# Will this change to a Trainium2 kernel pass its check?

The kernel runs 3 model parts in a row (gemma270, modernb, openelm) on the 8 cores of one Trainium2 chip. It is written with Tile and Bass and kept as a source tree under src/, which a build step joins into one file. The check builds it, runs it in the instruction-level simulator with the race detector on, and compares the outputs with a reference. The source before the change passes.

## The change

~~~diff
--- a/src/ahead.py
+++ b/src/ahead.py
@@ -1,18 +1,16 @@
-from src.common import gains, matrices
+from src.common import gains
 from src.common.order import Section
 from src.modernb import enter
 from src.modernb.config import HALO, OWN
 from src.openelm import cache
-def loads(k, weights):
+def small(k, *left):
     queue = k.nc.gpsimd
-    with Section(k, "after_weights") as s:
-        s.pool(queue.keepalive_nop([queue.lower_ap(weights[:])]))
-        s.ends(pool=[weights])
-    matrices.load(k, queue)
+    with Section(k, "left") as s:
+        queue.clobber_nop([queue.lower_ap(t[:]) for t in left])
+        s.pool(queue.keepalive_nop([queue.lower_ap(k.c.ones[:])]))
+        s.ends(pool=[*left, k.c.ones])
     enter.small(k, queue, queue.partition_id())
     cache.small(k, queue)
-def masks(k):
-    matrices.build(k)
     enter.mask(k)
 def constants(k):
     bank = k.arena.bank
--- a/src/common/flow.py
+++ b/src/common/flow.py
@@ -80,7 +80,7 @@
             for block, w in words.items():
                 found = set(np.unique(memory.words(memory.writer, block)[np.ix_(groups, w)]).tolist()) - {-1}
                 for other in (self.ops[n] for n in found):
-                    if other.lane != lane or (not out and lane != "pe"):
+                    if other.lane != lane or lane != "pe":
                         needs[other.lane] = max(needs.get(other.lane, -1), other.at)
                 if out:
                     for other in LANES:
--- a/src/common/matrices.py
+++ b/src/common/matrices.py
@@ -1,19 +1,18 @@
-from src.common import tables
-from src.common.arena import F32, P
-from src.common.order import Section
+from concourse import mybir
+from src.common.arena import P
+ALU = mybir.AluOpType
 class Matrices:
     def __init__(self, k):
         put = k.arena.shelf["const"].put
-        self.raw = k.arena.shelf["side"].put("c_square", [P, 4 * P], F32)
         self.block, self.turn, self.swap, self.fold = (put("c_" + n, [P, P]) for n in ("block", "turn", "swap", "fold"))
-def load(k, queue):
-    with Section(k, "matrices", alone=True) as s:
-        s.load(queue.dma_start(k.sq.raw[:], k.nc.inline_tensor(tables.square(), name="t_square")[:, :]))
-        s.ends(load=[k.sq.raw])
 def build(k):
-    nc, m = k.nc, k.sq
-    with Section(k, "matrices_cast") as s:
-        for i, dst in enumerate((m.block, m.turn, m.swap, m.fold)):
-            s.pool(nc.gpsimd.tensor_copy(dst[:], m.raw[:, P * i : P * i + P]))
-        s.ends(pool=[m.raw, m.block, m.turn, m.swap, m.fold])
+    nc, m, eye = k.nc.vector, k.sq, k.c.eye
+    for dst in (m.block, m.turn, m.swap):
+        nc.memset(dst[:], 0.0)
+    for lo in (0, 64):
+        nc.memset(m.block[lo : lo + 64, lo : lo + 64], 1.0)
+        nc.tensor_copy(m.swap[lo : lo + 64, 64 - lo : 128 - lo], eye[lo : lo + 64, lo : lo + 64])
+        nc.tensor_copy(m.turn[lo : lo + 32, lo + 32 : lo + 64], eye[lo : lo + 32, lo : lo + 32])
+        nc.tensor_scalar(m.turn[lo + 32 : lo + 64, lo : lo + 32], eye[lo + 32 : lo + 64, lo + 32 : lo + 64], -1.0, None, ALU.mult)
+    nc.tensor_tensor(m.fold[:], m.swap[:], eye[:], ALU.add)
 
--- a/src/common/tables.py
+++ b/src/common/tables.py
@@ -1,29 +1,14 @@
 import numpy as np
 FLOOR = -(2.0**100)
-def square():
-    n = np.arange(128)
-    block = (n[:, None] // 64 == n[None, :] // 64) * 1.0
-    turn = np.zeros((128, 128))
-    low = n[n % 64 < 32]
-    turn[low + 32, low] = -1.0
-    turn[low, low + 32] = 1.0
-    swap = np.eye(128)[(n + 64) % 128]
-    return np.concatenate([block, turn, swap, swap + np.eye(128)], axis=1).astype(np.float32)
 def gemma_keys():
     c, r, p = np.meshgrid(np.arange(2), np.arange(8), np.arange(16), indexing="ij")
     return (128 * c + 16 * (p // 2) + 2 * r + p % 2).reshape(1, 256).astype(np.float32)
 def gemma_rows():
     r, h, a = np.meshgrid(np.arange(8), np.arange(4), np.arange(32), indexing="ij")
     return (16 * (a // 2) + 2 * r + a % 2).reshape(8, 128).astype(np.float32)
-def modernb_keys():
-    own = np.arange(64.0)
-    return np.concatenate([own - 64, own + 64, own]).reshape(1, 192).astype(np.float32)
-def modernb_rows():
-    return np.tile(np.arange(64.0), 2).reshape(128, 1).astype(np.float32)
 def modernb_ends():
-    out = np.zeros((8, 192))
-    out[0, 0:64] = FLOOR
-    out[7, 64:128] = FLOOR
+    out = np.zeros((8, 2))
+    out[0, 0] = out[7, 1] = FLOOR
     return out.astype(np.float32)
 def openelm_pick():
     return np.eye(24)[:, 7::8].astype(np.float32)
--- a/src/gemma/order.py
+++ b/src/gemma/order.py
@@ -1,6 +1,6 @@
 from functools import partial
 from src import ahead
-from src.common import consts, gains
+from src.common import consts, gains, matrices
 from src.common.flow import Flow
 from src.common.pulse import beat
 from src.gemma import attn, gate, kv, load, norm, proj, query
@@ -23,6 +23,7 @@
     pl, bank = k.g, k.arena.bank
     consts.build(k)
     with Flow(k, "g_enter"):
+        matrices.build(k)
         beat(k, 6, 5, 4)
         for i, g in enumerate((pl.norm, pl.knorm, pl.qnorm)):
             gains.turn(k, g, bank[(2, 5, 7)[i]])
@@ -54,9 +55,7 @@
     send(k, l, b)
     k.stream.send(after=[b.ks, b.vs])
     if l == 0:
-        ahead.loads(k, w.down)
-    else:
-        ahead.masks(k)
+        ahead.small(k, b.ks, b.vs)
     with Flow(k, f"g{l}_attend"):
         query.project(k, l, b, w)
         attend(k, l, a, b, w)
--- a/src/modernb/enter.py
+++ b/src/modernb/enter.py
@@ -6,28 +6,29 @@
 ALU = mybir.AluOpType
 def small(k, queue, pid):
     nc, pl = k.nc, k.m
-    keys, rows, ends = (nc.inline_tensor(t, name=n) for t, n in ((tables.modernb_keys(), "t_mkeys"), (tables.modernb_rows(), "t_mrows"), (tables.modernb_ends(), "t_mends")))
+    ends = nc.inline_tensor(tables.modernb_ends(), name="t_mends")
     with Section(k, "m_small", alone=True) as s:
         for i, name in enumerate(("modernb_cos", "modernb_sin")):
             for dst, block in ((pl.turns[OWN], pid), (pl.turns[HALO][:64], (pid + 7) % 8), (pl.turns[HALO][64:], (pid + 1) % 8)):
                 s.load(queue.dma_start(dst[:, i, :32], k.ins[name][bass.ds(block * 64, 64), :]))
         gains.load(k, s, pl.norm, queue)
         gains.load(k, s, pl.norm2, queue)
-        s.load(queue.dma_start(pl.places[:, :ALL], keys[0:1, :].broadcast_to([128, ALL])))
-        s.load(queue.dma_start(pl.places[:, ALL : 2 * ALL], ends[bass.ds(pid, 1), :].broadcast_to([128, ALL])))
-        s.load(queue.dma_start(pl.places[:, 2 * ALL :], rows[:, :]))
-        s.ends(load=[*pl.turns.values(), pl.norm.raw, pl.norm2.raw, pl.places])
+        s.load(queue.dma_start(pl.ends[:], ends[bass.ds(pid, 1), :].broadcast_to([128, 2])))
+        s.ends(load=[*pl.turns.values(), pl.norm.raw, pl.norm2.raw, pl.ends])
 def mask(k):
-    nc, pl = k.nc, k.m
-    gap, end, own = pl.places[:, :ALL], pl.places[:, ALL : 2 * ALL], pl.places[:, 2 * ALL :]
+    nc, pl = k.nc.gpsimd, k.m
     with Section(k, "m_mask") as s:
-        nc.gpsimd.memset(pl.odd[:], 0.0)
-        nc.gpsimd.memset(pl.q[:], 0.0)
-        s.wait(nc.gpsimd, s.pool(nc.gpsimd.tensor_scalar(gap, gap, own, None, ALU.subtract)))
-        s.wait(nc.gpsimd, s.pool(nc.gpsimd.tensor_tensor(gap, gap, gap, ALU.mult)))
-        s.wait(nc.gpsimd, s.pool(nc.gpsimd.tensor_scalar(gap, gap, 64.0**2, tables.FLOOR, ALU.is_gt, ALU.mult)))
-        s.pool(nc.gpsimd.tensor_tensor(pl.band[:], gap, end, ALU.add))
-        s.ends(pool=[pl.odd, pl.q, pl.places, pl.band])
+        nc.memset(pl.odd[:], 0.0)
+        nc.memset(pl.q[:], 0.0)
+        s.wait(nc, s.pool(nc.memset(pl.band[:], 0.0)))
+        for lo in (0, 64):
+            for i, sign in enumerate((1, -1)):
+                part = pl.band[lo : lo + 64, 64 * i : 64 * i + 64]
+                s.wait(nc, s.pool(nc.affine_select(part, part, [[sign, 64]], ALU.is_ge, tables.FLOOR, base=0, channel_multiplier=-sign)))
+        for i in range(2):
+            part = pl.band[:, 64 * i : 64 * i + 64]
+            s.pool(nc.tensor_scalar(part, part, pl.ends[:, i : i + 1], None, ALU.add))
+        s.ends(pool=[pl.odd, pl.q, pl.ends, pl.band])
 def angles(k, n, bank):
     nc, pl, c, rows, at = k.nc, k.m, k.c, k.m.turns[n], HALO if n == OWN else 0
     copy = nc.scalar.copy if n == OWN else nc.vector.tensor_copy
--- a/src/modernb/plan.py
+++ b/src/modernb/plan.py
@@ -14,7 +14,7 @@
         self.cos, self.sin = side("m_cos", [P, ALL]), side("m_sin", [P, ALL])
         self.q = side("m_q", [P, PAIRS, P])
         self.band = const("m_band", [P, ALL])
-        self.places = side("m_places", [P, 2 * ALL + 1], F32)
+        self.ends = side("m_ends", [P, 2], F32)
         self.norm = Gains(k, "m_norm", ["modernb_g_a"], D, CH, 0.0, 1.0, "cache")
         self.norm2 = Gains(k, "m_norm2", ["modernb_g_m"], D, CH, 0.0, D**0.5, "cache")
         self.stat = {OWN: work("m_stat_own", [OWN, 16], F32), HALO: work("m_stat_halo", [HALO, 16], F32)}
~~~

## Review

The change drops the weights wait in src/ahead.py, builds matrices on the vector engine, and changes a condition in src/common/flow.py. Which needs does Flow add ahead of the condition near line 83?

~~~text
$ cat -n src/common/flow.py | sed -n '1,80p'
1	import numpy as np
2	from src.common.arena import WIDTH
3	QUEUES = {"tensor": "pe", "scalar": "act", "vector": "dve", "gpsimd": "pool"}
4	LANES = list(QUEUES.values())
5	class Op:
6	    def __init__(self, lane, at, engine, method, args, kwargs):
7	        self.lane, self.at, self.engine, self.method, self.args, self.kwargs = lane, at, engine, method, args, kwargs
8	        self.waits, self.marked, self.value, self.tensors, self.known = [], False, 0, {}, None
9	class Queue:
10	    def __init__(self, flow, lane, engine):
11	        self.flow, self.lane, self.engine = flow, lane, engine
12	    def __getattr__(self, method):
13	        return lambda *args, **kwargs: self.flow.add(self.lane, self.engine, method, args, kwargs)
14	class Recorder:
15	    def __init__(self, flow, nc):
16	        self.nc = nc
17	        for queue, lane in QUEUES.items():
18	            setattr(self, queue, Queue(flow, lane, getattr(nc, queue)))
19	    def __getattr__(self, name):
20	        return getattr(self.nc, name)
21	class Memory:
22	    def __init__(self):
23	        self.writer = {}
24	        self.reader = {}
25	        self.bank = {}
26	    def words(self, table, key):
27	        if key not in table:
28	            table[key] = np.full((4, 512), -1, np.int32)
29	        return table[key]
30	class Flow:
31	    def __init__(self, k, name):
32	        self.k, self.name = k, name
33	        self.ops, self.order, self.memory = [], {lane: [] for lane in LANES}, Memory()
34	        self.known = {lane: dict.fromkeys(LANES, -1) for lane in LANES}
35	    def __enter__(self):
36	        assert not self.k.flow, "a flow is open"
37	        self.nc, self.k.flow = Recorder(self, self.k.nc), self
38	        return self
39	    def __exit__(self, *error):
40	        self.k.flow = None
41	        if not error[0]:
42	            self.issue()
43	    def place(self, ap):
44	        where = self.k.arena.where.get(ap.tensor.name)
45	        assert where, f"{ap.tensor.name} has no place in the arena"
46	        space, base, size = where
47	        width = WIDTH[ap.dtype]
48	        row = size // width
49	        (step, count), *dims = ap.ap
50	        first, at = divmod(ap.offset, row)
51	        last = first + (step // row) * (count - 1) if count > 1 else first
52	        groups = list(range(first // 32, last // 32 + 1))
53	        at = np.array([at])
54	        for step, count in dims:
55	            at = np.unique((at[:, None] + step * np.arange(count if step else 1)[None, :]).ravel())
56	        words = (base + at * width) // 2
57	        if space == "psum":
58	            return groups, sorted({int(w) // 1024 for w in words})
59	        if width == 4:
60	            words = np.concatenate([words, words + 1])
61	        return groups, {int(b): words[words // 512 == b] % 512 for b in np.unique(words // 512)}
62	    def add(self, lane, engine, method, args, kwargs):
63	        op = Op(lane, len(self.order[lane]), engine, method, args, kwargs)
64	        number, memory = len(self.ops), self.memory
65	        self.ops.append(op)
66	        self.order[lane].append(op)
67	        named = [(i == 0, a) for i, a in enumerate(args)] + [(n in ("out", "accum_out"), a) for n, a in kwargs.items()]
68	        operands = [(out, a) for out, a in named if hasattr(a, "tensor") and hasattr(a, "ap")]
69	        needs, placed = {}, []
70	        for out, a in operands:
71	            op.tensors[a.tensor.name] = a.tensor
72	            groups, words = self.place(a)
73	            placed.append((out, groups, words))
74	            if isinstance(words, list):
75	                for other in LANES:
76	                    if other != lane:
77	                        last = max(memory.bank.get((b, g, other), -1) for b in words for g in groups)
78	                        needs[other] = max(needs.get(other, -1), last)
79	                continue
80	            for block, w in words.items():
~~~

Lines 62-80 show that add gathers needs per lane over operands of an op, with PSUM banks excluding the own lane; the condition itself stands below. Which same-lane needs do lines 80-150 keep for writes and reads, and how are waits issued?

~~~text
$ cat -n src/common/flow.py | sed -n '80,150p'
80	            for block, w in words.items():
81	                found = set(np.unique(memory.words(memory.writer, block)[np.ix_(groups, w)]).tolist()) - {-1}
82	                for other in (self.ops[n] for n in found):
83	                    if other.lane != lane or (not out and lane != "pe"):
84	                        needs[other.lane] = max(needs.get(other.lane, -1), other.at)
85	                if out:
86	                    for other in LANES:
87	                        if other != lane and (block, other) in memory.reader:
88	                            last = int(memory.reader[block, other][np.ix_(groups, w)].max())
89	                            needs[other] = max(needs.get(other, -1), last)
90	        self.wait(op, {other: at for other, at in needs.items() if at > self.known[lane][other]})
91	        for out, groups, words in placed:
92	            if isinstance(words, list):
93	                memory.bank.update({(b, g, lane): op.at for b in words for g in groups})
94	                continue
95	            for block, w in words.items():
96	                table = memory.words(memory.writer, block) if out else memory.words(memory.reader, (block, lane))
97	                table[np.ix_(groups, w)] = number if out else op.at
98	        return op
99	    def wait(self, op, needs):
100	        known = self.known[op.lane]
101	        wanted = {other: self.order[other][at] for other, at in needs.items()}
102	        for other, last in wanted.items():
103	            if not any(o != other and w.known[other] >= last.at for o, w in wanted.items()):
104	                last.marked = True
105	                op.waits.append(last)
106	        for last in wanted.values():
107	            for lane in LANES:
108	                known[lane] = max(known[lane], last.known[lane])
109	        op.known = dict(known) | {op.lane: op.at}
110	    def issue(self):
111	        sems, table, last = self.k.lanes.next(), {}, {}
112	        for op in self.ops:
113	            last.update({(op.lane, name): op for name in op.tensors})
114	        for op in last.values():
115	            op.marked = True
116	        for lane in LANES:
117	            for i, op in enumerate(op for op in self.order[lane] if op.marked):
118	                op.value = i + 1
119	        with self.k.tc.tile_critical(name=self.name, done=table):
120	            for op in self.ops:
121	                for other in op.waits:
122	                    op.engine.wait_ge(sems[other.lane], other.value)
123	                inst = getattr(op.engine, op.method)(*op.args, **op.kwargs)
124	                if op.marked:
125	                    inst.then_inc(sems[op.lane], 1)
126	            for (lane, name), op in last.items():
127	                table.setdefault((sems[lane], op.value), []).append(op.tensors[name][:])
~~~

Lines 83-84 with the new condition add a same-lane wait for a write after a write on act, dve and pool, and drop none. Remaining hazards: the removed wait on w.down, side-shelf offsets, the untraced first matrices ops, mask values, the band order on gpsimd. In src/gemma/order.py, what stands ahead of and behind ahead.loads and ahead.masks on the engines?

~~~text
$ cat -n src/gemma/order.py | sed -n '1,80p'
1	from functools import partial
2	from src import ahead
3	from src.common import consts, gains
4	from src.common.flow import Flow
5	from src.common.pulse import beat
6	from src.gemma import attn, gate, kv, load, norm, proj, query
7	from src.gemma.config import A, B, DOWN, ENTER, GROUPS, OUT
8	from src.modernb import enter as hand
9	def start(k):
10	    nc, pl = k.nc, k.g
11	    pid = nc.scalar.partition_id()
12	    load.small(k, nc.sync, pl.norm)
13	    load.small(k, nc.sync, pl.knorm, pl.qnorm)
14	    nc.scalar.preload_act_table_set("natural_log_exp_and_others")
15	    for t in pl.tok.values():
16	        load.rows(k, t, nc.scalar, pid)
17	        load.turns(k, t, nc.scalar, pid)
18	    k.stream.send(3)
19	    k.pid = nc.sync.partition_id()
20	    load.key_places(k, nc.sync)
21	    load.row_places(k, nc.sync, k.pid)
22	def enter(k):
23	    pl, bank = k.g, k.arena.bank
24	    consts.build(k)
25	    with Flow(k, "g_enter"):
26	        beat(k, 6, 5, 4)
27	        for i, g in enumerate((pl.norm, pl.knorm, pl.qnorm)):
28	            gains.turn(k, g, bank[(2, 5, 7)[i]])
29	        load.enter(k, pl.tok[A])
30	        beat(k, 6, 2, 4)
31	        norm.gained(k, pl.tok[A], pl.norm[0])
32	        norm.root(k, pl.tok[A], (ENTER[A][2], 0))
33	        norm.pre(k, pl.tok[A])
34	        beat(k, 6, 2, 4)
35	def layer(k, l):
36	    pl, w = k.g, k.gw[l]
37	    a, b = (pl.tok[g] for g in GROUPS)
38	    if l == 0:
39	        with Flow(k, "g0_keys"):
40	            load.angles(k, a)
41	            kv.make(k, l, a, w)
42	            load.enter(k, b)
43	        send(k, l, a)
44	        load.mask(k)
45	    with Flow(k, f"g{l}_ask"):
46	        norm.gained(k, b, pl.norm[l])
47	        norm.root(k, b, ((ENTER[B][2], 0), DOWN[B][2])[l])
48	        norm.pre(k, b)
49	        query.project(k, l, a, w)
50	        list(query.turn(k, a))
51	        if l == 0:
52	            load.angles(k, b)
53	        kv.make(k, l, b, w)
54	    send(k, l, b)
55	    k.stream.send(after=[b.ks, b.vs])
56	    if l == 0:
57	        ahead.loads(k, w.down)
58	    else:
59	        ahead.masks(k)
60	    with Flow(k, f"g{l}_attend"):
61	        query.project(k, l, b, w)
62	        attend(k, l, a, b, w)
63	        gated(k, l, a, b, w)
64	        down(k, l, a, b, w)
65	    k.stream.free(w.k, w.v, w.q, w.o, *w.gate, *w.up, w.down)
66	    if l == 0:
67	        k.stream.send(2)
68	        send(k, 1, a)
69	    else:
70	        k.stream.send(4, ahead=2)
71	def gated(k, l, a, b, w):
72	    nc, pl = k.nc, k.g
73	    norm.weigh(k, b, OUT[B][0], pl.norm[2 + l])
74	    gate.multiply(k, a, w, 0, False)
75	    norm.root(k, b, OUT[B][1])
76	    norm.post(k, b)
77	    norm.gained(k, b, pl.norm[4 + l])
78	    gate.multiply(k, a, w, 0, True)
79	    gate.multiply(k, a, w, 1, False)
80	    norm.root(k, b, OUT[B][2])
~~~

Lines 56-59 of src/gemma/order.py show masks ran at l of 1, while the new small also runs enter.mask at l of 0; this is the heavy hazard: m.odd, m.q, band may lie over memory still used in layer 0. How does the arena place the side shelf?

~~~text
$ cat -n src/common/arena.py | sed -n '1,60p'
1	from math import prod
2	from concourse import mybir
3	F32, BF16 = mybir.dt.float32, mybir.dt.bfloat16
4	WIDTH = {F32: 4, BF16: 2}
5	P = 128
6	MAP = {
7	    "const": (0, 4 * 1024),
8	    "wire": (4 * 1024, 32 * 1024),
9	    "work": (36 * 1024, 44 * 1024),
10	    "side": (80 * 1024, 18 * 1024),
11	    "cache": (98 * 1024, 10 * 1024),
12	    "ring": (108 * 1024, 99 * 1024 + 512),
13	}
14	PSUM = (2, 3, 1, 1, 1)
15	class Shelf:
16	    def __init__(self, arena, name):
17	        self.arena, self.name = arena, name
18	        first, size = MAP[name]
19	        self.first, self.at, self.end = arena.base + first, arena.base + first, arena.base + first + size
20	    def reopen(self):
21	        self.at = self.first
22	    def put(self, name, shape, dtype=BF16):
23	        size = WIDTH[dtype]
24	        for n in shape[1:]:
25	            size *= n
26	        here = self.at
27	        self.at = here + (size + 31) // 32 * 32
28	        assert self.at <= self.end, f"shelf {self.name} is full at {name}: {self.at - self.end} bytes over"
29	        return self.arena.at(name, shape, dtype, here)
30	class Arena:
31	    def __init__(self, nc):
32	        self.nc = nc
33	        total = max(first + size for first, size in MAP.values())
34	        self.base = (nc.sbuf_base + 63) // 64 * 64
35	        nc.alloc_sbuf_tensor("slab", [P, self.base - nc.sbuf_base + total], mybir.dt.uint8)
36	        self.shelf = {name: Shelf(self, name) for name in MAP}
37	        self.bank = []
38	        self.where = {}
39	        for size in PSUM:
40	            tensor = nc.alloc_psum_tensor(f"psum{len(self.bank)}", [P, 512 * size], F32)
41	            self.where[tensor.name] = "psum", 2048 * len(self.bank), 2048 * size
42	            self.bank += [Bank(tensor, i) for i in range(size)]
43	    def at(self, name, shape, dtype, offset):
44	        tensor = self.nc.alloc_sbuf_tensor_at(name, list(shape), dtype, offset=offset)
45	        self.where[tensor.name] = "sbuf", offset, prod(shape[1:]) * WIDTH[dtype]
46	        return tensor
47	class Bank:
48	    def __init__(self, psum, i):
49	        self.psum, self.first = psum, 512 * i
50	    def __getitem__(self, _):
51	        return self.psum[:]
52	def wide(bank, dims, at=0):
53	    return cut(bank.psum[:, bank.first + at :], dims)
54	def spread(k, rows, chunks, banks):
55	    count, n = chunks.shape[1:]
56	    for i, (bank, copy) in enumerate(zip(banks, (k.nc.vector.tensor_copy, k.nc.scalar.copy))):
57	        flat = wide(k.arena.bank[bank], [count, 64])[:n]
58	        for c in range(count):
59	            k.nc.tensor.matmul(flat[:, c, :], chunks[:, c, :], k.c.eye[:, 64 * i : 64 * i + 64], start=True, stop=True)
60	        part = rows[:, 64 * count * i : 64 * count * i + 64 * count]
~~~

The order in which plans are built and the shelves are reopened decides the overlaps. Which lines of src/ call reopen, build Matrices or plans, or put tensors on the side, const or cache shelves?

~~~text
$ grep -rnE 'reopen|Matrices\(|Plan\(|"cache"|"const"|"side"|self\.nc|def __init__\(self, k|\.sq\b' src
src/modernb/plan.py:6:    def __init__(self, k):
src/modernb/plan.py:7:        k.arena.shelf["work"].reopen()
src/modernb/plan.py:8:        work, side, const, wire = (k.arena.shelf[n].put for n in ("work", "side", "const", "wire"))
src/modernb/plan.py:18:        self.norm = Gains(k, "m_norm", ["modernb_g_a"], D, CH, 0.0, 1.0, "cache")
src/modernb/plan.py:19:        self.norm2 = Gains(k, "m_norm2", ["modernb_g_m"], D, CH, 0.0, D**0.5, "cache")
src/modernb/plan.py:33:        self.c, self.sq = work("m_c", [P, CH, OWN], F32), work("m_sq", [P, CH, OWN])
src/modernb/plan.py:42:    def __init__(self, k):
src/modernb/out.py:24:        rooted = norms.root(k, s, pl.rs[:], squared, c.eps(D, EPS), norms.squares(k, s, squared, pl.c[:], pl.sq[:], [centered]))
src/modernb/out.py:31:            pe=[w.o, pl.mix, pl.xb, pl.sq, c.ones, by, bm, bs],
src/modernb/out.py:33:            act=[pl.c, pl.sq, pl.rs, c.epsilon, bs],
src/gemma/proj.py:22:            s.act(nc.scalar.activation(t.sq[:], y, ACT.Square))
src/gemma/proj.py:23:        lanes = {"act": [bank, t.sq]} if chunks[-1] == CH - 1 else {}
src/gemma/norm.py:12:        norms.root(k, s, t.rs[:], total, k.c.eps(D, EPS), norms.sums(k, s, total, t.sq))
src/gemma/norm.py:20:    k.nc.scalar.activation(t.sq[:], t.x[:], ACT.Square)
src/gemma/plan.py:6:    def __init__(self, k, g):
src/gemma/plan.py:25:        self.sq = work("g_sq" + s, [P, CH, n])
src/gemma/plan.py:30:        self.out = shelf.arena.shelf["side"].put("g_rows" + s, [n, D])
src/gemma/plan.py:42:    def __init__(self, k):
src/gemma/plan.py:43:        work, wire, const = (k.arena.shelf[n].put for n in ("work", "wire", "const"))
src/gemma/plan.py:60:        self.places = k.arena.shelf["side"].put("g_places", [P, 256], F32)
src/gemma/plan.py:61:        self.place = k.arena.shelf["side"].put("g_place", [P, 1], F32)
src/gemma/plan.py:66:    def __init__(self, k, layer):
src/common/arena.py:7:    "const": (0, 4 * 1024),
src/common/arena.py:10:    "side": (80 * 1024, 18 * 1024),
src/common/arena.py:11:    "cache": (98 * 1024, 10 * 1024),
src/common/arena.py:20:    def reopen(self):
src/common/arena.py:32:        self.nc = nc
src/common/arena.py:44:        tensor = self.nc.alloc_sbuf_tensor_at(name, list(shape), dtype, offset=offset)
src/common/flow.py:16:        self.nc = nc
src/common/flow.py:20:        return getattr(self.nc, name)
src/common/flow.py:31:    def __init__(self, k, name):
src/common/flow.py:37:        self.nc, self.k.flow = Recorder(self, self.k.nc), self
src/common/gains.py:6:    def __init__(self, k, name, names, width, each, add, times, shelf="side"):
src/common/gains.py:11:        self.cols = k.arena.shelf["const"].put(f"{name}_cols", [P, self.chunks, self.rows], F32)
src/common/stream.py:12:    def __init__(self, k):
src/common/stream.py:20:            self.shelf.reopen()
src/common/order.py:11:    def __init__(self, k, name, alone=False):
src/common/consts.py:7:    def __init__(self, k):
src/common/consts.py:8:        put = k.arena.shelf["const"].put
src/common/matrices.py:5:    def __init__(self, k):
(68 lines in all)
~~~

No line read reopens side, so on it the tensors follow one another. The build order and the nc property are not yet shown. What do the lines of src/main.py hold?

~~~text
$ grep -rnE . src/main.py
1:from src.schedule import run
2:def input_shard_spec():
3:    cores = ("core_a", "core_b", "hbm")
4:    return {
5:        "openelm_k_past": (cores, None, None, None),
6:        "openelm_v_past": (cores, None, None, None),
7:        "openelm_w_gate": (None, cores),
8:        "openelm_w_up": (None, cores),
9:        "openelm_w_down": (cores, None),
10:    }
11:def tile_stack_gemma270_modernb_openelm_kernel(tc, ins, outs):
12:    run(tc, ins, outs)
~~~

The dtype, size and writer of c.eye and c.ones decide whether the new matrices come out right. What does src/common/consts.py build, and in which section?

~~~text
$ cat -n src/common/consts.py | sed -n '1,60p'
1	from concourse import mybir
2	from src.common.arena import F32, P
3	from src.common.order import Section
4	ALU = mybir.AluOpType
5	EPSILONS = [1e-5, 640 * 1e-6, 256 * 1e-6, 768 * 1e-5, 768 * 1e-6, 1536 * 1e-6, 64 * 1e-6]
6	class Consts:
7	    def __init__(self, k):
8	        put = k.arena.shelf["const"].put
9	        self.eye = put("c_eye", [P, P])
10	        self.ones = put("c_ones", [P, P])
11	        self.epsilon = put("c_eps", [P, len(EPSILONS)], F32)
12	    def ident(self, n=P):
13	        return self.eye[:n, :n]
14	    def eps(self, width, eps):
15	        at = EPSILONS.index(width * eps)
16	        return self.epsilon[:, at : at + 1]
17	def build(k):
18	    nc, c = k.nc, k.c
19	    with Section(k, "consts") as s:
20	        ones = s.pool(nc.gpsimd.memset(c.ones[:], 1.0))
21	        s.wait(nc.gpsimd, ones)
22	        nc.gpsimd.affine_select(c.eye[:], c.ones[:], [[-1, P]], ALU.is_equal, 0.0, base=0, channel_multiplier=1)
23	        for i, eps in enumerate(EPSILONS):
24	            last = nc.gpsimd.memset(c.epsilon[:, i : i + 1], eps)
25	        s.pool(last)
26	        s.ends(pool=[c.ones, c.eye, c.epsilon])
~~~

The call stream.send(after=[b.ks, b.vs]) stands directly ahead of the changed call. Which queue carries the weight loads, and how does after order them?

~~~text
$ cat -n src/common/stream.py | sed -n '1,80p'
1	from src.common.arena import BF16
2	RING, PIECE, AHEAD = 10, 2560, 3
3	class Load:
4	    def __init__(self, tensor, dst, src, span):
5	        self.tensor, self.dst, self.src, self.span, self.sem = tensor, dst, src, span, None
6	        count, parts = dst.shape[1:3]
7	        size = (span.stop - span.start) // count
8	        step, cut = max(1, PIECE // size), -(-size // PIECE)
9	        cuts = [slice(parts * i // cut, parts * (i + 1) // cut) for i in range(cut)]
10	        self.pieces = [(slice(i, min(i + step, count)), part) for i in range(0, count, step) for part in cuts]
11	class Stream:
12	    def __init__(self, k):
13	        self.k, self.shelf, self.loads, self.sent, self.turn, self.live = k, k.arena.shelf["ring"], [], 0, 0, {}
14	        self.sems = [k.tc.alloc_semaphore(f"stream{i}") for i in range(RING)]
15	    def plan(self, name, shape, src, rows=slice(None), view=None):
16	        size = 2
17	        for n in shape[1:]:
18	            size *= n
19	        if self.shelf.at + size > self.shelf.end:
20	            self.shelf.reopen()
21	        first = self.shelf.at
22	        tensor = self.shelf.put(name, shape, BF16)
23	        self.loads.append(Load(tensor, view(tensor[:]) if view else tensor[rows], src, range(first, self.shelf.at)))
24	        return tensor
25	    def ready(self, most, pieces):
26	        out = []
27	        for load in self.loads[self.sent : self.sent + (most or len(self.loads))]:
28	            held = [other for name, other in self.live.items() if name != load.tensor.name]
29	            if any(load.span.start < other.stop and other.start < load.span.stop for other in held):
30	                break
31	            self.live[load.tensor.name] = load.span
32	            while load.pieces and len(out) != pieces:
33	                out.append((load, load.pieces.pop(0)))
34	            if load.pieces:
35	                break
36	            self.sent += 1
37	        return out
38	    def next(self):
39	        self.turn += 1
40	        return self.sems[self.turn % RING]
41	    def send(self, most=None, after=(), pieces=None, ahead=AHEAD):
42	        nc, table, count, last, sent = self.k.nc, {}, {}, {}, []
43	        todo = self.ready(most, pieces)
44	        if not todo:
45	            return
46	        with self.k.tc.tile_critical(name=f"stream{self.turn}", done=table):
47	            if after:
48	                nc.sync.clobber_nop([nc.sync.lower_ap(t[:]) for t in after])
49	            for load, piece in todo:
50	                if not sent or sent[-1] is not load:
51	                    sent.append(load)
52	                    started = 0
53	                if started == ahead and len(sent) > 1:
54	                    nc.sync.wait_ge(*last[sent[-2]])
55	                started += 1
56	                sem = load.sem = load.sem or self.next()
57	                count[sem.name] = count.get(sem.name, 0) + 16
58	                nc.sync.dma_start(load.dst[:, *piece], load.src[:, *piece]).then_inc(sem, 16)
59	                last[load] = sem, count[sem.name]
60	            table |= {point: [load.tensor[:]] for load, point in last.items()}
61	            table[last[sent[0]]].extend(t[:] for t in after)
62	    def hold(self, *tensors):
63	        sem, nc = self.next(), self.k.nc
64	        with self.k.tc.tile_critical(name="hold", done={(sem, 1): [t[:] for t in tensors]}):
65	            nc.sync.keepalive_nop([nc.sync.lower_ap(t[:]) for t in tensors]).then_inc(sem, 1)
66	    def end(self):
67	        assert self.sent == len(self.loads), f"not loaded: {[load.tensor.name for load in self.loads[self.sent :]]}"
68	    def free(self, *tensors):
69	        for tensor in tensors:
70	            del self.live[tensor.name]
71	def packed(matrix, rows=128):
72	    return matrix.rearrange("(p c) n -> p c n", p=rows)
73	def blocks(matrix, rows=128):
74	    return matrix.rearrange("(c p) n -> p c n", p=rows)
75	def groups(matrix, each, rows=128):
76	    return matrix.rearrange("(c p e) n -> p c e n", p=rows, e=each)
77	def grouped(each):
78	    return lambda t: t.rearrange("p (c e) n -> p c e n", e=each)
~~~

What does src/schedule.py hold?

~~~text
$ grep -rnE . src/schedule.py
1:from src.common import exchange
2:from src.gemma import order as gemma
3:from src.kernel import Kernel, destinations
4:from src.modernb import order as modernb
5:from src.openelm import order as openelm
6:def run(tc, ins, outs):
7:    with tc.manual_schedule():
8:        k = Kernel(tc, ins, outs)
9:        with exchange.open_all(tc, destinations(k)) as collective:
10:            k.x = exchange.Exchange(collective)
11:            gemma.start(k)
12:            gemma.enter(k)
13:            for l in range(2):
14:                gemma.layer(k, l)
15:            modernb.layer(k)
16:            openelm.layer(k)
~~~

src/schedule.py lines 11-16 give the order: gemma layers 0 and 1, then modernb. The partition origin of affine_select remains open. Which lines in the engine pages of docs describe it, or the channel multiplier?

~~~text
$ grep -rnE '[Aa]ffine.?[Ss]elect|channel_multiplier|start partition|first partition' docs/trainium-docs/engines
(library or docs, not printed)
~~~

Whether k.nc records inside g_enter, and in which order the plans are placed, is open. What does src/kernel.py hold?

~~~text
$ grep -rnE . src/kernel.py
1:from src.common import consts, matrices
2:from src.common.arena import Arena
3:from src.common.order import Lanes
4:from src.common.stream import Stream
5:from src.gemma import plan
6:from src.gemma.config import GROUPS
7:from src.modernb import plan as m_plan
8:from src.openelm import plan as e_plan
9:class Kernel:
10:    def __init__(self, tc, ins, outs):
11:        self.tc, self.ins, self.outs, self.flow = tc, ins, outs, None
12:        self.arena, self.lanes = Arena(tc.nc), Lanes(tc)
13:        self.stream = Stream(self)
14:        self.c, self.sq = consts.Consts(self), matrices.Matrices(self)
15:        self.turn64 = self.sq.turn
16:        self.g = plan.Plan(self)
17:        self.gw = [plan.Weights(self, l) for l in range(2)]
18:        self.m, self.mw = m_plan.Plan(self), m_plan.Weights(self)
19:        self.kpast = e_plan.past(self, "k_past")
20:        self.e, self.ew = e_plan.Plan(self), e_plan.Weights(self)
21:    @property
22:    def nc(self):
23:        return self.flow.nc if self.flow else self.tc.nc
24:def destinations(k):
25:    g, m, e = k.g, k.m, k.e
26:    kept = [t for l in range(2) for group in GROUPS for t in (g.keys[l][group], g.vals[l][group])]
27:    return [t[:] for t in (*kept, m.own, m.halo, e.last, e.every, e.parts)] + [g.y0[:, :, :], m.y1[:, :, :]]
~~~

src/kernel.py line 23 gives the recorder inside a Flow, so the new matrices ops are recorded. Where p starts on a slice is not settled. How do the cores count partitions for a pattern that starts at 64?

~~~text
$ cat -n docs/trainium-docs/engines/04-gpsimd-engine.md | sed -n '284,300p'
(library or docs, not printed)
~~~

For the engine FIFO path the GpSimd page gives core k the 16 partitions from P+16k on, P being where the pattern starts (usually 0; cores 0 and 1 also reach 32, 64 and 96). That does not say how a select counts its rows; at 64 it likely counts from its slice. Does the changed kernel pass?

## Verdict

1. The change builds the square matrices on dve inside g_enter, drops c_square and m_places, replaces the wait on w.down by a clobber of b.ks and b.vs, and moves m_mask to layer 0.
2. Flow: src/common/flow.py line 83 kept same-lane needs for reads only. The new condition also keeps them for writes outside pe, so each block copy waits for its memset. The waits point to earlier operations of the lane, so they close no cycle.
3. Matrices: src/kernel.py line 23 gives the recorder, and the slices of c.eye give the old turn and swap, fold is swap plus c.eye, and memsets of 0.0 and 1.0 give the old block. Each copy keeps its partitions.
4. Memory: src/common/arena.py lines 23-29 place side tensors one behind another. The reopen calls listed are for work and ring, so the early memsets of m.odd and m.q share no bytes with gemma tensors.
5. Section left: src/common/stream.py lines 47-61 already clobber the same tensors on sync and release them by the first load. Pool waits for earlier work, so a cycle is unlikely.
6. Mask: the selects fill j<r and j>r with FLOOR, as the squared gap above 4096 did; the ends add the same FLOOR. The weightiest risk is the partition origin at 64, likely the slice. That remains open and is weighed as harmless.

Forecast: passes.

## The check

~~~text
tile_stack_gemma270_modernb_openelm.py: 43 modules, 1929 lines
Relative error of output 0 in the simulator: 5.701e-03
Relative error of output 1 in the simulator: 6.490e-03
Relative error of output 2 in the simulator: 6.877e-03
1 passed
~~~

## What the pass rests on

The changed kernel passed; its outputs match to 6.9e-3 at most. Its block copies overwrite bytes that dve memsets wrote, ordered by line 83 of src/common/flow.py. Which docs lines say how the race detector treats two writes of one engine?

~~~text
$ grep -rnE 'same engine|same-engine|RaceCondition|race detector|write.after.write|WAW' docs/trainium-docs
(library or docs, not printed)
~~~

What do lines 78 to 92 of src/common/flow.py read now, and does the write branch still skip readers of the own lane?

~~~text
$ cat -n src/common/flow.py | sed -n '78,92p'
78	                        needs[other] = max(needs.get(other, -1), last)
79	                continue
80	            for block, w in words.items():
81	                found = set(np.unique(memory.words(memory.writer, block)[np.ix_(groups, w)]).tolist()) - {-1}
82	                for other in (self.ops[n] for n in found):
83	                    if other.lane != lane or lane != "pe":
84	                        needs[other.lane] = max(needs.get(other.lane, -1), other.at)
85	                if out:
86	                    for other in LANES:
87	                        if other != lane and (block, other) in memory.reader:
88	                            last = int(memory.reader[block, other][np.ix_(groups, w)].max())
89	                            needs[other] = max(needs.get(other, -1), last)
90	        self.wait(op, {other: at for other, at in needs.items() if at > self.known[lane][other]})
91	        for out, groups, words in placed:
92	            if isinstance(words, list):
~~~

The current line 83 is as in the change, and a write skips own-lane readers at line 87. The docs grep pointed to docs/trainium-docs/engines/02-vector-engine.md lines 325-333. Are two dve writes of the same bytes ordered there without a semaphore?

~~~text
$ cat -n docs/trainium-docs/engines/02-vector-engine.md | sed -n '312,332p'
(library or docs, not printed)
~~~

For two dve ops in direct succession with no semaphore, in the default relaxed ordering mode, the vector page reports stale data in the reads after a write that it measured; the lines did not settle two writes. The build of the matrices writes parts of m.block, m.turn and m.swap twice on dve, so line 83 of src/common/flow.py is the tested guard. Does the race detector report the pair once the same-lane write wait is gone?

In src/common/flow.py line 83 the condition makes a write on act, dve or pool wait for the earlier write of the same lane to the same bytes. In g_enter it orders the memset of m.block, m.swap and m.turn before the dve memset and copies that fill their blocks. With the old condition only reads keep a same-lane wait, so nothing in Flow orders the dve memset of 1.0 into m.block after the memset that cleared it, and the run should likely stop on a data race between two dve writes.

~~~diff
--- a/src/common/flow.py
+++ b/src/common/flow.py
@@ -80,7 +80,7 @@
             for block, w in words.items():
                 found = set(np.unique(memory.words(memory.writer, block)[np.ix_(groups, w)]).tolist()) - {-1}
                 for other in (self.ops[n] for n in found):
-                    if other.lane != lane or lane != "pe":
+                    if other.lane != lane or (not out and lane != "pe"):
                         needs[other.lane] = max(needs.get(other.lane, -1), other.at)
                 if out:
                     for other in LANES:
~~~

The build should succeed; the simulator's race detector likely stops with RaceCondition on a write after write between a dve memset and a later dve memset or copy into m.block, m.swap or m.turn.

~~~text
tile_stack_gemma270_modernb_openelm.py: 43 modules, 1929 lines
E   concourse.bass_interp.WorkerRaceCondition: Worker process crashed during simulation: 1 (exit code 1), 2 (exit code 1), 3 (exit code 1), 4 (exit code 1), 6 (exit code 1), 7 (exit code 1), 8 (exit code 1)
E   Worker 1 raised bass_rust.RaceCondition: Single-core race (core 0)
E   WRITE(timed_kernel/c_block_99) without proper synchronization with prior op WRITE(timed_kernel/c_block_99) which is DVE instruction #1, but this WRITE is only synchronized with DVE instructions through #0.
E   Prior Instruction I-387 : DVE Memset out=[dt.uint32@timed_kernel/c_block_99_set:[[64, 128], [1, 64]]] mode=Const constant=0  layer=timed_kernel
E   Current Instruction I-390 : DVE Memset out=[dt.bfloat16@timed_kernel/c_block_99_set:[[128, 64], [1, 64]]] mode=Const constant=16256  layer=timed_kernel
E   Prior WRITE AP: PhysicalAccessPattern(ap=[[64, 128], [1, 64]], offset=0, dtype=dt.uint32, dynamic_ap_info=None, memref='timed_kernel/c_block_99', memsetref='timed_kernel/c_block_99_set', shape_register=None, bass_ap=None)
E   Current WRITE AP: PhysicalAccessPattern(ap=[[128, 64], [1, 64]], offset=0, dtype=dt.bfloat16, dynamic_ap_info=None, memref='timed_kernel/c_block_99', memsetref='timed_kernel/c_block_99_set', shape_register=None, bass_ap=None)
E   Shadow view of prior WRITE:6
E   Shadow view of current WRITE:10
E   Prior Instruction Traceback:
E     File "test_sim_stack_gemma270_modernb_openelm.py", line 1161, in test_tile_stack_gemma270_modernb_openelm
E       _rtest()
E     File "test_sim_stack_gemma270_modernb_openelm.py", line 867, in test_tile_stack_gemma270_modernb_openelm
E       _ret = tile_stack_gemma270_modernb_openelm_kernel(tc, ins, outs)
E     File "src/main.py:12, in tile_stack_gemma270_modernb_openelm_kernel
E       schedule__run(tc, ins, outs)
E     File "src/schedule.py:12, in schedule__run
E       gemma_order__enter(k)
E     File "src/gemma/order.py:25, in gemma_order__enter
E       with common_flow__Flow(k, "g_enter"):
E     File "src/common/flow.py:42, in __exit__
E       self.issue()
E     File "src/common/flow.py:123, in issue
E       inst = getattr(op.engine, op.method)(*op.args, **op.kwargs)
E   Current Instruction Traceback:
E     File "test_sim_stack_gemma270_modernb_openelm.py", line 1161, in test_tile_stack_gemma270_modernb_openelm
E       _rtest()
E     File "test_sim_stack_gemma270_modernb_openelm.py", line 867, in test_tile_stack_gemma270_modernb_openelm
E       _ret = tile_stack_gemma270_modernb_openelm_kernel(tc, ins, outs)
E     File "src/main.py:12, in tile_stack_gemma270_modernb_openelm_kernel
E       schedule__run(tc, ins, outs)
E     File "src/schedule.py:12, in schedule__run
E       gemma_order__enter(k)
E     File "src/gemma/order.py:25, in gemma_order__enter
E       with common_flow__Flow(k, "g_enter"):
E     File "src/common/flow.py:42, in __exit__
E       self.issue()
E     File "src/common/flow.py:123, in issue
E       inst = getattr(op.engine, op.method)(*op.args, **op.kwargs)
E   caused by RuntimeError: in instruction I-390: OpDebugInfo(OpDebugInfoData { op_name: None, tensorizer_id: None, filename: Some("tile_stack_gemma270_modernb_openelm.py"), lineno: Some(716), bass_funcname: Some("common_flow__Flow.issue"), kernel_name: Some("test_tile_stack_gemma270_modernb_openelm:timed_kernel"), 
E   (The other workers' errors are in this exception's `raised`, and on stderr.)
1 failed
~~~

## Why

The new src/common/matrices.py clears m.block, m.turn and m.swap on dve with memsets, then writes parts of them again on dve inside the Flow g_enter. Line 83 of src/common/flow.py, as changed, counts the earlier write of the same lane among the needs of the later one outside pe, and that version passed. With only the old condition put back, worker 1 raised RaceCondition: the memset of 1.0 into part of c_block was not synchronized with the memset that had cleared it. The runs do not isolate the affine_select slices at partition 64, the section left, or m_mask at layer 0. The old condition held in the source where gpsimd copied each matrix once from c_square in a Section, and failed with the overlapping dve writes in g_enter, where the new condition held.

Read before the verdict: src/common/flow.py:1-80, src/common/flow.py:80-150, src/gemma/order.py:1-80, src/common/arena.py:1-60, src/common/consts.py:1-60, src/common/stream.py:1-80, docs/trainium-docs/engines/04-gpsimd-engine.md:284-300.
